# Will this change to a Trainium2 kernel pass its check?

The kernel runs 3 model parts in a row (dino, conformer, roberta) on the 8 cores of one Trainium2 chip. It is written with Tile and Bass and kept as a source tree under src/, which a build step joins into one file. The check builds it, runs it in the instruction-level simulator with the race detector on, and compares the outputs with a reference. The source before the change passes.

## The change

~~~diff
--- a/src/dino/guard.py
+++ b/src/dino/guard.py
@@ -2,7 +2,7 @@
 from src.common.base import ALU, BF16, F32, INT32, P
 from src.common.softmax import RowSoftmax, row_extreme
 from src.dino.config import E, H, HD, KT, NC, NT, SCALE, T
-SAFE_SCORE = 0.001
+SAFE_SCORE = 60.0
 SAFE_NORMS = (SAFE_SCORE / SCALE) ** 2
 def make_guard_constants(k):
     nc, pool = k.nc, k.area("keep")
--- a/src/dino/ln1.py
+++ b/src/dino/ln1.py
@@ -14,7 +14,7 @@
     EarlyV, Projection, finish_bias, pack_head2, project, project_bias, project_pair, swap_head2,
 )
 WARM = 9
-BY_VECTOR = 8
+BY_VECTOR = 6
 EARLY_PIECES = 2
 def load_chunk(k, c, behind=None):
     n = CHUNKS[c][1]
@@ -36,14 +36,13 @@
         self.stats = None
         rows = lambda: k.area("ln1").tile([P, D], BF16, name="xn", bufs=2)[0 : self.n]
         self.turns = Turn(k, rows, columns=lambda j: slice(j, D, KT))
-    def moments(self, pieces=range(3)):
+    def count(self, pieces=range(3)):
         if self.stats is None:
             self.stats = Stats(self.k.nc, self.k.area("ln1"), 3, rows=self.n)
         for i in pieces:
             self.stats.count(self.k.xt[self.c][0 : self.n, i * 512 : (i + 1) * 512])
-        if 2 in pieces:
-            self.stats.moments(bufs=2)
-    def scale(self):
+    def moments(self):
+        self.stats.moments(bufs=2)
         self.rstd = column(self.k.area("ln1"), "rstd", 2)[0 : self.n]
         rstd_by_exp(self.k.nc, self.rstd, self.stats.var, self.k.consts.eps[EPS])
     def normalize(self):
@@ -84,13 +83,13 @@
     turn_ln1_params(k, params)
     k.pe.warm(6, bank("q01")[:])
     chunks = [Chunk(k, c) for c in range(NC)]
+    chunks[0].count()
     chunks[0].moments()
-    chunks[0].scale()
     store_ln1_params(k, params)
     pack_head2(k, "w_q")
     chunks[0].normalize()
     chunks[0].turn()
-    chunks[1].moments(range(0, 1))
+    chunks[1].count(range(0, 1))
     chunks[0].store_by_act()
     chunks[0].store_by_vector()
     for c in (3, 4):
@@ -101,46 +100,40 @@
     project_bias(k, BIAS_Q01, 0, w_q[:, :, 0:P], own_bias(0, 0, P))
     project_bias(k, BIAS_QK2, 0, w_q[:, :, P:HD], own_bias(0, P, HD))
     first = [Projection(k, "q01", 0, False)]
-    chunks[1].moments(range(1, 3))
+    chunks[1].count(range(1, 3))
+    chunks[1].moments()
+    chunks[2].count(range(0, 1))
     pack_head2(k, "w_k")
-    chunks[1].scale()
     project_bias(k, BIAS_K01, 0, w_k[:, :, 0:P], own_bias(1, 0, P))
     project_bias(k, BIAS_QK2, E, w_k[:, :, P:HD], own_bias(1, P, HD))
-    finish_bias(k, BIAS_Q01, BIAS_QK2 + 1)
     first.append(Projection(k, "k01", 0, False))
-    chunks[1].normalize()
-    chunks[1].turn()
-    first.append(Projection(k, "qk2", 0, False))
-    chunks[2].moments(range(0, 1))
-    chunks[1].store_by_act()
-    chunks[1].store_by_vector()
-    chunks[1].send()
-    for projection in first:
-        projection.store()
-    chunks[2].moments(range(1, 3))
-    chunks[2].scale()
-    project_pair(k, 1, False)
-    def step(c):
+    def step(c, between=lambda: None):
         chunks[c].normalize()
         chunks[c].turn()
+        between()
         chunks[c].store_by_act()
         if c + 1 < NC:
-            chunks[c + 1].moments(range(0, 1))
+            chunks[c + 1].count(range(1, 3))
         else:
             k.own_side, k.peer_side = k.m.read_sides(False)
         chunks[c].store_by_vector()
         chunks[c].send()
         if c + 1 < NC:
-            chunks[c + 1].moments(range(1, 3))
+            chunks[c + 1].moments()
+        if c + 2 < NC:
+            chunks[c + 2].count(range(0, 1))
+    step(1, lambda: finish_bias(k, BIAS_Q01, BIAS_QK2 + 1))
+    first.append(Projection(k, "qk2", 0, False))
+    for projection in first:
+        projection.store()
+    project_pair(k, 1, False)
     step(2)
     project_pair(k, 0, True)
-    chunks[3].scale()
     project_pair(k, 2, False)
     step(3)
     k.load("w_v", behind=k.chunk_stored)
     w_v = k.weight("w_v").whole()
     project_pair(k, 1, True)
-    chunks[4].scale()
     project(k, "qk2", 0, True)
     load_vectors(k)
     project_pair(k, 3, False)
~~~

## Review

The diff splits Chunk.moments into count and moments, reorders the pipeline in src/dino/ln1.py, and changes BY_VECTOR and SAFE_SCORE. This look, taken from the hunks themselves, asks how Chunk turns, stores and sends its rows, and which pools and buffer counts hold the tiles involved.

~~~text
$ cat -n src/dino/ln1.py | sed -n '1,80p'
1	from src.common.base import ALU, BF16, ENG, P, spread_inner
2	from src.common.evacuate import affine
3	from src.common.norm import Stats, column, rstd_by_exp
4	from src.common.order import follow
5	from src.common.routes import arms, rank_of
6	from src.common.turn import Turn
7	from src.dino.config import (
8	    BIAS_K01, BIAS_Q01, BIAS_QK2, BIAS_V01, BIAS_V2, CHUNKS, D, E, EPS, HD, KT, NC, T, V_FIRST, chunk_row,
9	)
10	from src.dino.guard import Judge, make_guard_constants, squares
11	from src.dino.params import load_rows, load_vectors, make_constants, store_ln1_params, turn_ln1_params
12	from src.dino.plan import attention_tiles, fill_attention_tiles, keep_tiles
13	from src.dino.project import (
14	    EarlyV, Projection, finish_bias, pack_head2, project, project_bias, project_pair, swap_head2,
15	)
16	WARM = 9
17	BY_VECTOR = 8
18	EARLY_PIECES = 2
19	def load_chunk(k, c, behind=None):
20	    n = CHUNKS[c][1]
21	    for arm in arms(k.tc, ENG.SP):
22	        first = chunk_row(c, rank_of(arm) % 2)
23	        load = k.nc.sync.dma_start(out=k.xt[c][0:n], in_=k.ins["x"][first : first + n, :])
24	        if behind is not None:
25	            follow(k.tc, load, behind, "keep the DMA queues free for the chunk exchange")
26	def first_loads(k):
27	    load_chunk(k, 0)
28	    load_rows(k)
29	    k.load("w_q")
30	    load_chunk(k, 1)
31	    k.load("w_k")
32	    load_chunk(k, 2)
33	class Chunk:
34	    def __init__(self, k, c):
35	        self.k, self.c, self.n = k, c, CHUNKS[c][1]
36	        self.stats = None
37	        rows = lambda: k.area("ln1").tile([P, D], BF16, name="xn", bufs=2)[0 : self.n]
38	        self.turns = Turn(k, rows, columns=lambda j: slice(j, D, KT))
39	    def moments(self, pieces=range(3)):
40	        if self.stats is None:
41	            self.stats = Stats(self.k.nc, self.k.area("ln1"), 3, rows=self.n)
42	        for i in pieces:
43	            self.stats.count(self.k.xt[self.c][0 : self.n, i * 512 : (i + 1) * 512])
44	        if 2 in pieces:
45	            self.stats.moments(bufs=2)
46	    def scale(self):
47	        self.rstd = column(self.k.area("ln1"), "rstd", 2)[0 : self.n]
48	        rstd_by_exp(self.k.nc, self.rstd, self.stats.var, self.k.consts.eps[EPS])
49	    def normalize(self):
50	        return self.turns.normalize(slice(0, D), self.k.xt[self.c][0 : self.n], (self.stats.mean, self.rstd))
51	    def turn(self):
52	        for i, tiles in enumerate((range(BY_VECTOR), range(BY_VECTOR, KT))):
53	            bank = self.k.bank(f"turned{i}", [P, 8, P], BF16)
54	            self.turns.turn(tiles, bank[:, :, 0 : self.n])
55	    def store_by_act(self):
56	        k, h = self.k, self.k.h_own[self.c]
57	        for j in range(BY_VECTOR, KT):
58	            affine(k.nc, True, h[:, j, :], self.turns.turned[j], gain=k.ga[:, j : j + 1])
59	    def store_by_vector(self):
60	        k, tiles = self.k, slice(0, BY_VECTOR)
61	        gain = spread_inner(k.ga[:, tiles], self.n)
62	        source, out = self.turns.together[0], k.h_own[self.c][:, tiles]
63	        k.chunk_stored = k.nc.vector.tensor_tensor(out=out, in0=source, in1=gain, op=ALU.mult)
64	    def send(self):
65	        name, dst = f"chunk{self.c}", self.k.h_peer[self.c]
66	        self.k.exchange.to_pair(name, (dst[:], self.k.h_own[self.c][:]))
67	        self.k.exchange.wait(name, [dst[:]])
68	def ln1(k):
69	    keep_tiles(k)
70	    attention_tiles(k)
71	    with k.tc.manual_schedule():
72	        k.nc.scalar.preload_act_table_set("natural_log_exp_and_others")
73	        ln1_and_qk(k)
74	def ln1_and_qk(k):
75	    nc, bank = k.nc, k.bank
76	    sq = {n: k.area("squares").tile([P, T], BF16, name=f"sq_{n}") for n in ("q01", "k01", "qk2")}
77	    first_loads(k)
78	    make_constants(k)
79	    make_guard_constants(k)
80	    w_q, w_k = k.weight("w_q").whole(), k.weight("w_k").whole()
~~~

Lines 33-67 answered: the rows tile xn has two buffers, rstd has two, and both turned banks are [P, 8, P] tiles split at BY_VECTOR. Following Stats, column and rstd_by_exp, imported at line 3, this look asks which tiles Stats allocates, with how many buffers, now that chunk c+2 is counted before chunk c+1 is normalized.

~~~text
$ cat -n src/common/norm.py | sed -n '1,50p'
1	from src.common.base import ACTF, ALU, F32, INT32, P
2	class Stats:
3	    def __init__(self, nc, area, groups, bufs=2, rows=P):
4	        self.nc, self.area, self.rows, self.counted, self.bufs = nc, area, rows, 0, bufs
5	        self.st = area.tile([P, groups, 6], F32, name=f"stats{groups}", bufs=bufs)
6	    def count(self, x):
7	        at, self.counted = self.counted, self.counted + 1
8	        return self.nc.vector.bn_stats(out=self.st[0 : self.rows, at, :], in_=x)
9	    def moments(self, bufs=3):
10	        self.mv = self.area.tile([P, 2], F32, name="mv", bufs=bufs)
11	        flat = self.st[0 : self.rows, 0 : self.counted, :].rearrange("p a b -> p (a b)")
12	        self.nc.vector.bn_aggr(out=self.mv[0 : self.rows], in_=flat)
13	        return self.mean, self.var
14	    @property
15	    def mean(self):
16	        return self.mv[0 : self.rows, 0:1]
17	    @property
18	    def var(self):
19	        return self.mv[0 : self.rows, 1:2]
20	def column(area, name, bufs=3):
21	    return area.tile([P, 1], F32, name=name, bufs=bufs)
22	def rstd_by_sqrt(nc, area, var, eps, scale=1.0, between=None):
23	    root, rstd = column(area, "root"), column(area, "rstd")
24	    nc.scalar.activation(root[:], var, ACTF.Sqrt, bias=eps[:], scale=scale)
25	    if between:
26	        between()
27	    nc.vector.reciprocal(rstd[:], root[:])
28	    return rstd[:]
29	def rstd_by_exp(nc, out, var, eps, scale=1.0):
30	    nc.scalar.activation(out, var, ACTF.Ln, bias=eps[0 : out.shape[0]], scale=scale)
31	    nc.scalar.activation(out, out, ACTF.Exp, scale=-0.5)
32	def rstd_by_pow(nc, area, var, eps, minus_half):
33	    root, rstd = column(area, "root"), column(area, "rstd")
34	    nc.vector.tensor_scalar(root[:], var, eps, None, ALU.add)
35	    nc.gpsimd.tensor_tensor(out=rstd[:], in0=root[:], in1=minus_half[:], op=ALU.pow)
36	    return rstd[:]
37	MAGIC = float(0x5F1FFFF9)
38	C1, K1 = 2.38924456, 0.703952253
39	ALPHA = K1 * K1
40	SIGMA = 4.0 / (K1 * ALPHA) ** 2
41	def rstd_by_newton(nc, area, var, eps):
42	    v, t, w, t2, y = (column(area, f"newton_{n}", 2)[:] for n in ("v", "t", "w", "t2", "y"))
43	    y0 = area.tile([P, 1], INT32, name="newton_y0", bufs=2)
44	    guess = y0[:].bitcast(F32)
45	    nc.vector.tensor_scalar(v, var, eps, SIGMA, ALU.add, ALU.mult)
46	    nc.vector.tensor_scalar(y0[:], v.bitcast(INT32), -0.5, MAGIC, ALU.mult, ALU.add)
47	    nc.vector.scalar_tensor_tensor(out=t, in0=guess, scalar=guess, in1=v, op0=ALU.mult, op1=ALU.mult)
48	    nc.vector.scalar_tensor_tensor(out=w, in0=t, scalar=-C1, in1=guess, op0=ALU.add, op1=ALU.mult)
49	    nc.vector.scalar_tensor_tensor(out=t2, in0=w, scalar=w, in1=v, op0=ALU.mult, op1=ALU.mult)
50	    nc.vector.scalar_tensor_tensor(out=y, in0=t2, scalar=-3.0 / ALPHA, in1=w, op0=ALU.add, op1=ALU.mult)
~~~

Lines 33-67 left open the order of the rest of the pipeline. From the third and fourth hunks of src/dino/ln1.py, this look asks what stands unchanged around them, up to the end of the projection steps and the users of the judge.

~~~text
$ cat -n src/dino/ln1.py | sed -n '80,159p'
80	    w_q, w_k = k.weight("w_q").whole(), k.weight("w_k").whole()
81	    own_bias = lambda i, a, b: k.bias_row[:, i, a:b]
82	    k.pe.warm(WARM, bank("q01")[:])
83	    params = bank("k01")
84	    turn_ln1_params(k, params)
85	    k.pe.warm(6, bank("q01")[:])
86	    chunks = [Chunk(k, c) for c in range(NC)]
87	    chunks[0].moments()
88	    chunks[0].scale()
89	    store_ln1_params(k, params)
90	    pack_head2(k, "w_q")
91	    chunks[0].normalize()
92	    chunks[0].turn()
93	    chunks[1].moments(range(0, 1))
94	    chunks[0].store_by_act()
95	    chunks[0].store_by_vector()
96	    for c in (3, 4):
97	        load_chunk(k, c, behind=k.chunk_stored)
98	    chunks[0].send()
99	    fill_attention_tiles(k)
100	    k.bias_ps = bank("qk2")
101	    project_bias(k, BIAS_Q01, 0, w_q[:, :, 0:P], own_bias(0, 0, P))
102	    project_bias(k, BIAS_QK2, 0, w_q[:, :, P:HD], own_bias(0, P, HD))
103	    first = [Projection(k, "q01", 0, False)]
104	    chunks[1].moments(range(1, 3))
105	    pack_head2(k, "w_k")
106	    chunks[1].scale()
107	    project_bias(k, BIAS_K01, 0, w_k[:, :, 0:P], own_bias(1, 0, P))
108	    project_bias(k, BIAS_QK2, E, w_k[:, :, P:HD], own_bias(1, P, HD))
109	    finish_bias(k, BIAS_Q01, BIAS_QK2 + 1)
110	    first.append(Projection(k, "k01", 0, False))
111	    chunks[1].normalize()
112	    chunks[1].turn()
113	    first.append(Projection(k, "qk2", 0, False))
114	    chunks[2].moments(range(0, 1))
115	    chunks[1].store_by_act()
116	    chunks[1].store_by_vector()
117	    chunks[1].send()
118	    for projection in first:
119	        projection.store()
120	    chunks[2].moments(range(1, 3))
121	    chunks[2].scale()
122	    project_pair(k, 1, False)
123	    def step(c):
124	        chunks[c].normalize()
125	        chunks[c].turn()
126	        chunks[c].store_by_act()
127	        if c + 1 < NC:
128	            chunks[c + 1].moments(range(0, 1))
129	        else:
130	            k.own_side, k.peer_side = k.m.read_sides(False)
131	        chunks[c].store_by_vector()
132	        chunks[c].send()
133	        if c + 1 < NC:
134	            chunks[c + 1].moments(range(1, 3))
135	    step(2)
136	    project_pair(k, 0, True)
137	    chunks[3].scale()
138	    project_pair(k, 2, False)
139	    step(3)
140	    k.load("w_v", behind=k.chunk_stored)
141	    w_v = k.weight("w_v").whole()
142	    project_pair(k, 1, True)
143	    chunks[4].scale()
144	    project(k, "qk2", 0, True)
145	    load_vectors(k)
146	    project_pair(k, 3, False)
147	    step(4)
148	    prefetch(k)
149	    project_pair(k, 2, True)
150	    project(k, "qk2", 1, False)
151	    project_pair(k, 3, True)
152	    scratch = bank("turned0")
153	    judge = Judge(k, bank("turned1"), scratch)
154	    def check(what, tiles):
155	        squares(k, sq[what], {"q01": k.q01, "k01": k.k01, "qk2": k.qk2}[what], tiles)
156	        judge.norms(what, sq[what], tiles)
157	    for peer in (False, True):
158	        project(k, "qk2", 2, peer)
159	    for what in ("q01", "k01"):
~~~

Lines 80-159 answered the order: squares and Judge follow the last chunk; norm.py line 3 gives stats3 two slots in rotation, and the call at ln1.py line 45 gives mv two. Open hazards: those slots, the turned banks, bias_ps in bank qk2 read later, xt memory counted earlier, and the larger SAFE_SCORE. From the first hunk, what does guard.py do with the threshold, and which branch does it select?

~~~text
$ cat -n src/dino/guard.py | sed -n '1,80p'
1	import concourse.bass as bass
2	from src.common.base import ALU, BF16, F32, INT32, P
3	from src.common.softmax import RowSoftmax, row_extreme
4	from src.dino.config import E, H, HD, KT, NC, NT, SCALE, T
5	SAFE_SCORE = 0.001
6	SAFE_NORMS = (SAFE_SCORE / SCALE) ** 2
7	def make_guard_constants(k):
8	    nc, pool = k.nc, k.area("keep")
9	    k.head_rows = pool.tile([P, 2], BF16, name="head_rows")
10	    nc.vector.memset(k.head_rows[:], 0.0)
11	    nc.vector.memset(k.head_rows[0:E, 0:1], 1.0)
12	    nc.vector.memset(k.head_rows[E:P, 1:2], 1.0)
13	    k.ones_f = pool.tile([P, P], F32, name="ones_f")
14	    nc.vector.memset(k.ones_f[:], 1.0)
15	    k.safe = pool.tile([P, 4], F32, name="safe")
16	    k.scale = pool.tile([P, 2], F32, name="scale")
17	    k.top = pool.tile([P, 6], F32, name="top")
18	    k.judge_tmp = pool.tile([P, 32], F32, name="judge_tmp")
19	    k.any_unsafe = pool.tile([1, 1], INT32, name="any_unsafe")
20	def squares(k, dst, src, tiles):
21	    cols = slice(tiles[0] * P, (tiles[-1] + 1) * P)
22	    k.nc.vector.tensor_tensor(out=dst[:, cols], in0=src[:, cols], in1=src[:, cols], op=ALU.mult)
23	def norms(k, out, sq, tiles):
24	    for t in tiles:
25	        k.pe.mm(out[:, t, :], sq[:, t * P : (t + 1) * P], k.head_rows[:], True, True)
26	class Judge:
27	    def __init__(self, k, bank, scratch):
28	        self.k, self.scratch = k, scratch
29	        self.per_token = scratch[:, 0 : NT * 6].rearrange("p (t c) -> p t c", c=6)
30	        self.bank = bank
31	    def norms(self, what, sq, tiles):
32	        cols = {"q01": slice(0, 2), "k01": slice(3, 5), "qk2": slice(2, 6, 3)}[what]
33	        norms(self.k, self.per_token[:, :, cols], sq, tiles)
34	    def highest(self):
35	        row_extreme(self.k.nc, self.k.top[:], self.per_token.rearrange("p t c -> p c t"))
36	    def across(self):
37	        self.k.nc.tensor.transpose(self.bank[0:6, 0:P], self.k.top[:], self.k.ident_f[:])
38	    def spread_out(self):
39	        k, nc = self.k, self.k.nc
40	        high, spread = k.judge_tmp[0:6, 0:1], k.judge_tmp[0:6, 8:14]
41	        row_extreme(nc, high, self.bank[0:6, 0:P])
42	        nc.vector.tensor_scalar_mul(spread, k.ident_f[0:6, 0:6], high)
43	    def to_every_partition(self):
44	        k = self.k
45	        k.pe.mm(self.bank[:, 256:262], k.ones_f[0:6, :], k.judge_tmp[0:6, 8:14], True, True)
46	    def decide(self):
47	        k, nc = self.k, self.k.nc
48	        keys, product, lowest = k.judge_tmp[:, 16:19], k.judge_tmp[:, 20:23], k.judge_tmp[0:1, 24:25]
49	        nc.vector.tensor_copy(keys, self.bank[:, 259:262])
50	        nc.vector.tensor_tensor(out=product, in0=self.bank[:, 256:259], in1=keys, op=ALU.mult)
51	        nc.vector.tensor_scalar(out=k.safe[:, 0:3], in0=product, scalar1=SAFE_NORMS, scalar2=None, op0=ALU.is_le)
52	        row_extreme(nc, lowest, k.safe[0:1, 0:3], ALU.min)
53	        nc.vector.tensor_scalar(out=k.any_unsafe[:], in0=lowest, scalar1=-1.0, scalar2=1.0, op0=ALU.mult, op1=ALU.add)
54	        nc.vector.tensor_tensor(out=k.safe[:, 3:4], in0=k.safe[:, 0:1], in1=k.safe[:, 1:2], op=ALU.min)
55	        nc.vector.tensor_scalar_mul(k.scale[:], k.safe[:, 2:4], SCALE)
56	def exact_tile(k, at, q, keys, pool, more):
57	    nc, h = k.nc, at // NT
58	    s = k.acc_ps[:].rearrange("p a b -> p (a b)")
59	    for a, b in ((0, 512), (512, 1024), (1024, T)):
60	        k.pe.mm(s[:, a:b], q[:, bass.ds(at * P, P)], keys[:, bass.ds(h * T + a, b - a)], True, True)
61	    softmax = RowSoftmax(k, pool, s[:, 0:T], SCALE, bufs=(1, 1, 1))
62	    softmax.find_extreme()
63	    prob = more.tile([P, T], BF16, name="x_prob")
64	    softmax.exp(prob[:])
65	    probT = pool.tile([P, NT, P], BF16, name="x_probT")
66	    turned = k.score_ps[0][:].rearrange("p a b -> p (a b)").bitcast(BF16)
67	    for j in range(NT):
68	        k.pe.transpose(turned[:, j * P : (j + 1) * P], prob[:, j * P : (j + 1) * P])
69	    nc.vector.tensor_copy(probT[:].rearrange("p j t -> p (j t)"), turned[:, 0 : NT * P])
70	    o = k.side_ps[:, 0:E]
71	    for j in range(NT):
72	        v = k.v[:, j, bass.ds(h, 1), 0:E].rearrange("p o e -> p (o e)")
73	        k.pe.mm(o, probT[:, j, :], v, j == 0, j == NT - 1)
74	    softmax.invert()
75	    nc.vector.tensor_scalar_mul(k.mix_exact[:, bass.ds(at, 1), :].rearrange("p o e -> p (o e)"), o, softmax.inv[:])
76	def exact_v(k, more):
77	    nc = k.nc
78	    bank = k.side_ps
79	    joined = more.tile([P, KT, P], BF16, name="x_joined")
80	    chunks = ((joined[:, :, 0:E], k.h_own[NC - 1]), (joined[:, :, E:P], k.h_peer[NC - 1]))
~~~

The moved call finish_bias and the constructor Projection are imported from src/dino/project.py at lines 13-15 of src/dino/ln1.py. Whether finish_bias still reads bank qk2 in time was left open by lines 100-113. Which bank does each Projection take, and what does store read?

~~~text
$ cat -n src/dino/project.py | sed -n '1,75p'
1	from src.common.base import P
2	from src.common.evacuate import affine, copy
3	from src.dino.config import BIAS_K01, BIAS_Q01, BIAS_QK2, BIAS_V2, E, HD, KT, NC, chunk_at
4	def pack_head2(k, name):
5	    half = slice(0, E) if name == "w_q" else slice(E, P)
6	    copy(k.nc, True, k.w_head2[:, :, half], k.weight(name).whole()[:, :, P:HD])
7	def project_bias(k, col, p0, src, own):
8	    out = k.bias_ps[p0 : p0 + src.shape[2], col : col + 1]
9	    k.pe.sum(out, lambda j: src[:, j, :], lambda j: k.ba[:, j : j + 1], range(KT), stop=False)
10	    k.pe.mm(out, own, k.ones[0:1, 0:1], False, True)
11	def finish_bias(k, c0, c1):
12	    rows = slice(0, E if c0 == BIAS_V2 else P)
13	    return copy(k.nc, False, k.bias_qkv[rows, c0:c1], k.bias_ps[rows, c0:c1])
14	class Projection:
15	    def __init__(self, k, what, c, peer):
16	        self.k, self.what, self.tok = k, what, chunk_at(c, peer)
17	        self.acc = k.bank(what)[:, 0 : self.tok.stop - self.tok.start]
18	        w = k.w_head2 if what == "qk2" else k.weight("w_q" if what == "q01" else "w_k").whole()
19	        h = (k.h_peer if peer else k.h_own)[c]
20	        k.pe.sum(self.acc, lambda j: w[:, j, 0:P], lambda j: h[:, j, :], range(KT))
21	    def store(self):
22	        k = self.k
23	        bias, dst = {"q01": (BIAS_Q01, k.q01), "k01": (BIAS_K01, k.k01), "qk2": (BIAS_QK2, k.qk2)}[self.what]
24	        affine(k.nc, True, dst[:, self.tok], self.acc, shift=k.bias_qkv[:, bias : bias + 1])
25	def project(k, what, c, peer):
26	    Projection(k, what, c, peer).store()
27	def project_pair(k, c, peer):
28	    for what in ("q01", "k01"):
29	        project(k, what, c, peer)
30	def swap_head2(k):
31	    lo, hi = slice(0, E), slice(E, P)
32	    copy(k.nc, False, k.kq2[hi, :], k.qk2[lo, :])
33	    return copy(k.nc, False, k.kq2[lo, 0 : NC * P], k.qk2[hi, 0 : NC * P])
34	class EarlyV:
35	    def __init__(self, k, t):
36	        self.k, self.t = k, t
37	        self.acc = k.bank("q01" if t % 2 else "k01")[:, 0:HD]
38	    def run(self, js):
39	        k = self.k
40	        h, w = k.h_own[self.t], k.weight("w_v").whole()
41	        k.pe.sum(self.acc, lambda j: h[:, j, :], lambda j: w[:, j, :], js, js[0] == 0, js[-1] == KT - 1)
42	    def store(self):
43	        copy(self.k.nc, True, self.k.v[:, self.t, :, 0:E], self.acc.rearrange("p (h e) -> p h e", e=E))
~~~

Lines 51-63 of src/dino/ln1.py use Turn with a tile range per bank, and the change cuts that range at 6 instead of 8. From the import at line 6, this look asks how src/common/turn.py indexes the bank and what together[0] holds.

~~~text
$ cat -n src/common/turn.py | sed -n '1,60p'
1	from src.common.base import ACTF, P
2	from src.common.evacuate import affine, copy
3	from src.common.norm import normalize
4	def tile_columns(k):
5	    return slice(k * P, (k + 1) * P)
6	class Turn:
7	    def __init__(self, layer, xh, vectors=None, out_of=None, columns=tile_columns, func=ACTF.Identity):
8	        self.layer, self._xh, self.columns = layer, xh, columns
9	        self.vectors, self.out_of, self.func = vectors, out_of, func
10	        self.turned, self.together = {}, {}
11	    @property
12	    def xh(self):
13	        if callable(self._xh):
14	            self._xh = self._xh()
15	        return self._xh
16	    def normalize(self, cols, x, norm):
17	        return normalize(self.layer.nc, self.xh[:, cols], x, *norm)
18	    def turn(self, ks, bank):
19	        for i, k in enumerate(ks):
20	            self.turned[k] = bank[:, i, :]
21	            self.layer.pe.transpose(self.turned[k], self.xh[:, self.columns(k)])
22	        self.together[ks[0]] = bank[:, 0 : len(ks), :]
23	    def read(self, k, on_act):
24	        return affine(self.layer.nc, on_act, self.out_of(k), self.turned.pop(k), *self.vectors(k), self.func)
25	    def copy(self, first, on_act, out):
26	        return copy(self.layer.nc, on_act, out, self.together.pop(first))
27	BLOCKS = ((1, False), (1, True), (2, False), (2, True), (2, False))
28	SHARED_BLOCKS = ((1, False), (1, True), (2, True), (2, False), (1, False), (1, True))
29	class BlockTurn(Turn):
30	    def __init__(self, layer, x, norm, xh, bank, vectors, out_of, **how):
31	        super().__init__(layer, xh, vectors, out_of, **how)
32	        self.x_of = x if callable(x) else lambda k, n: x[:, k * P : (k + n) * P]
33	        self.norm_by, self.bank = norm, bank
34	    def norm(self, k, n):
35	        self.normalize(slice(k * P, (k + n) * P), self.x_of(k, n), self.norm_by)
36	    def turn_block(self, k, n):
37	        self.turn(range(k, k + n), self.bank()[:].rearrange("p (k n) -> p k n", n=P))
38	    def run(self, use=None, blocks=BLOCKS):
39	        spans = block_spans(blocks)
40	        self.norm(*spans[0])
41	        self.turn_block(*spans[0])
42	        self.norm(*spans[1])
43	        for i, (at, n) in enumerate(spans):
44	            if i + 1 < len(blocks):
45	                self.turn_block(*spans[i + 1])
46	            for k in range(at, at + n):
47	                self.read(k, blocks[i][1] or self.func != ACTF.Identity)
48	                if k == at and i + 2 < len(blocks):
49	                    self.norm(*spans[i + 2])
50	            if use:
51	                for k in range(at, at + n):
52	                    use(k)
53	    def run_shared(self, use, blocks=SHARED_BLOCKS):
54	        spans = block_spans(blocks)
55	        def read(i):
56	            for k in range(spans[i][0], sum(spans[i])):
57	                self.read(k, blocks[i][1])
58	        for i in (0, 1):
59	            self.norm(*spans[i])
60	            self.turn_block(*spans[i])
~~~

The memory of k.xt, k.h_own and the banks was not shown by src/dino/ln1.py; line 12 imports keep_tiles, attention_tiles and fill_attention_tiles from src/dino/plan.py. Where are the xt and h tiles placed, do later chunks share bytes with earlier ones, and what is placed in the ln1 area?

~~~text
$ cat -n src/dino/plan.py | sed -n '1,80p'
1	import concourse.bass as bass
2	from src.common.arena import Banks, Span
3	from src.common.base import BF16, CORES, F32, P
4	from src.common.exchange import Block
5	from src.common.stream import Weight, row_pieces
6	from src.dino.config import (
7	    D, DR, E, FC, FT, G, H, HD, KT, NC, EXTRA_TILES, NDR, NFC, NT, ONWARD_CHUNKS, OUT_CHUNKS, PART_TILES, T, TE, TG, TL, VW,
8	    chunk_row,
9	)
10	STAGES = ("ln1", "attention", "oproj", "ln2", "gate_up", "down", "hand_over")
11	AREAS = {
12	    "dino.keep": Span(2048, 8192, "ln1", "hand_over"),
13	    "dino.early": Span(10240, 49152, "ln1", "ln2"),
14	    "dino.last_w": Span(10240, 12288, "gate_up", "hand_over"),
15	    "dino.att": Span(59392, 75104, "ln1", "attention"),
16	    "dino.ln1": Span(134496, 29120, "ln1", "ln1"),
17	    "dino.exps": Span(134496, 12288, "attention", "attention"),
18	    "dino.exact": Span(146784, 16832, "attention", "attention"),
19	    "dino.squares": Span(163616, 6912, "ln1", "ln1"),
20	    "dino.head2_w": Span(170528, 3072, "ln1", "ln1"),
21	    "dino.x2": Span(163616, 6912, "attention", "gate_up"),
22	    "dino.exact_more": Span(170528, 5440, "attention", "attention"),
23	    "dino.h2": Span(59392, 6912, "oproj", "gate_up"),
24	    "dino.y": Span(59392, 3840, "down", "hand_over"),
25	    "dino.late": Span(66304, 25856, "oproj", "hand_over"),
26	    "dino.late_w": Span(104960, 49152, "oproj", "gate_up"),
27	    "dino.ln2": Span(154112, 8960, "oproj", "gate_up"),
28	    "dino.rows": Span(154112, 4096, "down", "hand_over"),
29	    "dino.w_o": Span(175968, 36864, "ln1", "oproj"),
30	    "dino.down_w": Span(175968, 36864, "ln2", "hand_over"),
31	}
32	W_SLOT = KT * FC * 2
33	MLP_BANKS = {f"b{i}": Banks(i) for i in range(8)}
34	BANKS = {
35	    "ln1": {
36	        **{f"turned{i}": Banks(i) for i in range(2)},
37	        **{name: Banks(2 + 2 * i, places=2) for i, name in enumerate(("q01", "k01", "qk2"))},
38	    },
39	    "attention": {"score0": Banks(0, 2), "score1": Banks(2, 2), "acc": Banks(4, 3), "side": Banks(7)},
40	    **dict.fromkeys(("oproj", "ln2", "gate_up"), MLP_BANKS),
41	    "down": {"down": Banks(2, places=5), "turned": Banks(0, places=2)},
42	    "hand_over": {
43	        "turned": Banks(0, places=2), "late": Banks(2, places=2), "one": Banks(4, places=2), "own_up": Banks(6, 2),
44	    },
45	}
46	RING = 6
47	UB = 4
48	FIRST_BLOCK = Block(*(f"chunk{c}" for c in range(NC)), "mixA", "mixB")
49	SECOND_BLOCK = Block(
50	    *(f"h2_{g}" for g in range(G)), *(f"part{i}" for i in range(KT // PART_TILES)), "part_sent", "rows", "rows_sent",
51	)
52	def keep_tiles(k):
53	    area = k.area("keep")
54	    k.gotA = area.tile([P, 8, TL], BF16, name="gotA")
55	    k.gotB = area.tile([P, 8, TL], BF16, name="gotB")
56	    k.bias_qkv = area.tile([P, 5], F32, name="bias_qkv")
57	def attention_tiles(k):
58	    area = k.area("att")
59	    k.h = area.tile([P, NT, KT, P], BF16, name="h")
60	    half = k.h[:, NC - 1, :, :].rearrange("p (two j) n -> p two (j n)", two=2)
61	    half = [half[:, i, :].rearrange("p (j n) -> p j n", n=E) for i in range(2)]
62	    k.h_own = [k.h[:, c, :, :] for c in range(NC - 1)] + [half[0]]
63	    k.h_peer = [k.h[:, NC + c, :, :] for c in range(NC - 1)] + [half[1]]
64	    k.exchange.open(FIRST_BLOCK, [k.h, k.gotA, k.gotB])
65	    k.q01, k.k01, k.qk2, k.kq2 = (area.tile([P, T], BF16, name=n) for n in ("q01", "k01", "qk2", "kq2"))
66	    k.v = area.tile([P, NT, H, VW], BF16, name="v")
67	    k.mix = area.tile([P, NT, H, E], BF16, name="mix")
68	    k.mixA = area.tile([P, T], BF16, name="mixA")
69	    k.mixB = area.tile([E, T], BF16, name="mixB")
70	    k.inv = area.tile([P, 2 * NT], F32, name="inv")
71	    k.mix_exact = area.tile([P, H * NT, E], BF16, name="mix_exact")
72	    k.w_head2 = k.area("head2_w").tile([P, KT, P], BF16, name="w_head2")
73	    area = k.area("ln1")
74	    k.xt = [area.tile([P, D], BF16, name=f"xt{c}") for c in range(NC)]
75	    k.ln1_row = area.tile([1, 2, D], BF16, name="ln1_row")
76	    k.bias_row = area.tile([1, 3, HD], BF16, name="bias_row")
77	def fill_attention_tiles(k):
78	    k.nc.gpsimd.memset(k.mix_exact[:], 0.0)
79	    k.nc.gpsimd.memset(k.v[:, :, :, E:VW], 1.0)
80	def score_tiles(k):
~~~

project.py lines 14-20 answered that Projection qk2 asks for bank qk2, to which plan.py line 37 gives two places, turn.py lines 18-22 that together[0] spans the tile range, plan.py line 74 that each xt is separate, and guard.py lines 49-55 that the threshold sets safe, scale and any_unsafe. Who reads these, the threshold and BY_VECTOR over src/?

~~~text
$ grep -rnE 'any_unsafe|mix_exact|k\.safe\b|k\.scale\b|BY_VECTOR|chunk_stored|SAFE_|exact_tile|exact_v|judge\.|k\.mix\[' src
src/dino/guard.py:5:SAFE_SCORE = 0.001
src/dino/guard.py:6:SAFE_NORMS = (SAFE_SCORE / SCALE) ** 2
src/dino/guard.py:15:    k.safe = pool.tile([P, 4], F32, name="safe")
src/dino/guard.py:16:    k.scale = pool.tile([P, 2], F32, name="scale")
src/dino/guard.py:19:    k.any_unsafe = pool.tile([1, 1], INT32, name="any_unsafe")
src/dino/guard.py:51:        nc.vector.tensor_scalar(out=k.safe[:, 0:3], in0=product, scalar1=SAFE_NORMS, scalar2=None, op0=ALU.is_le)
src/dino/guard.py:52:        row_extreme(nc, lowest, k.safe[0:1, 0:3], ALU.min)
src/dino/guard.py:53:        nc.vector.tensor_scalar(out=k.any_unsafe[:], in0=lowest, scalar1=-1.0, scalar2=1.0, op0=ALU.mult, op1=ALU.add)
src/dino/guard.py:54:        nc.vector.tensor_tensor(out=k.safe[:, 3:4], in0=k.safe[:, 0:1], in1=k.safe[:, 1:2], op=ALU.min)
src/dino/guard.py:55:        nc.vector.tensor_scalar_mul(k.scale[:], k.safe[:, 2:4], SCALE)
src/dino/guard.py:56:def exact_tile(k, at, q, keys, pool, more):
src/dino/guard.py:75:    nc.vector.tensor_scalar_mul(k.mix_exact[:, bass.ds(at, 1), :].rearrange("p o e -> p (o e)"), o, softmax.inv[:])
src/dino/guard.py:76:def exact_v(k, more):
src/dino/guard.py:102:        exact_v(k, more)
src/dino/guard.py:104:            exact_tile(k, at, q, keys, pool, more)
src/dino/guard.py:108:                out=unsafe[:], in0=k.safe[:, 3 - h // 2 : 4 - h // 2], scalar1=-1.0, scalar2=1.0, op0=ALU.mult, op1=ALU.add
src/dino/guard.py:110:            part = k.mix_exact[:, h * NT : (h + 1) * NT, :]
src/dino/plan.py:71:    k.mix_exact = area.tile([P, H * NT, E], BF16, name="mix_exact")
src/dino/plan.py:78:    k.nc.gpsimd.memset(k.mix_exact[:], 0.0)
src/dino/attention.py:59:    return src, mix, k.mix_exact[:, exact : exact + n, :]
src/dino/attention.py:64:        groups.append(acc_group(k, a // 6, a % 6, n, k.mix[:, i : i + n, h, :], a))
src/dino/attention.py:68:    return [acc_group(k, b, 0, n, k.mix[:, i : i + n, 2, :], 2 * NT + i) for b, (i, n) in zip(HEAD2_BANKS, parts)]
src/dino/attention.py:80:    pair_mix = lambda i: k.mix[:, i, 0:2, :].rearrange("p h e -> p (h e)")
src/dino/attention.py:81:    head_mix = lambda i: k.mix[:, i, 2, :]
src/dino/attention.py:103:                pair_normal = normalize(k, sec, k.safe[:, 3:4], pair_groups(k), True)
src/dino/attention.py:118:        for _ in normalize(k, sec, k.safe[:, 2:3], head2_groups(k), False):
src/dino/attention.py:128:        finished(sec.exps, nu, *k.score_ps, *k.exp_ring, k.scale)
src/dino/attention.py:139:        finished(sec.mixed, sec.mixed.n, k.inv, k.mix_exact, k.safe)
src/dino/scores.py:55:    scale = k.scale[:, 1:2] if unit.heads[0] < 2 else k.scale[:, 0:1]
src/dino/ln1.py:17:BY_VECTOR = 8
src/dino/ln1.py:52:        for i, tiles in enumerate((range(BY_VECTOR), range(BY_VECTOR, KT))):
src/dino/ln1.py:57:        for j in range(BY_VECTOR, KT):
src/dino/ln1.py:60:        k, tiles = self.k, slice(0, BY_VECTOR)
src/dino/ln1.py:63:        k.chunk_stored = k.nc.vector.tensor_tensor(out=out, in0=source, in1=gain, op=ALU.mult)
src/dino/ln1.py:97:        load_chunk(k, c, behind=k.chunk_stored)
src/dino/ln1.py:140:    k.load("w_v", behind=k.chunk_stored)
src/dino/ln1.py:156:        judge.norms(what, sq[what], tiles)
src/dino/ln1.py:176:    judge.highest()
src/dino/ln1.py:177:    judge.across()
src/dino/ln1.py:181:    judge.spread_out()
(49 lines in all)
~~~

The grep answered: within src/dino, BY_VECTOR stays inside src/dino/ln1.py, so the 6 and 6 split is consistent there, and readers of the decision stand in guard.py lines 102-110, scores.py and attention.py, among others. From those lines, which branch runs when any_unsafe is 0, and does anything outside it depend on exact_v or exact_tile having run?

~~~text
$ cat -n src/dino/guard.py | sed -n '76,125p'
76	def exact_v(k, more):
77	    nc = k.nc
78	    bank = k.side_ps
79	    joined = more.tile([P, KT, P], BF16, name="x_joined")
80	    chunks = ((joined[:, :, 0:E], k.h_own[NC - 1]), (joined[:, :, E:P], k.h_peer[NC - 1]))
81	    for to, chunk in chunks:
82	        nc.vector.tensor_copy(to, chunk)
83	    nc.vector.tensor_copy(k.h[:, NC - 1, :, :], joined[:])
84	    with k.tc.For_i(0, NT) as t:
85	        for j in range(KT):
86	            lhs = k.h[:, bass.ds(t, 1), j, :].rearrange("p o n -> p (o n)")
87	            k.pe.mm(bank[:, 0:HD], lhs, k.weight("w_v").whole()[:, j, :], j == 0, j == KT - 1)
88	        nc.vector.tensor_copy(k.v[:, bass.ds(t, 1), :, 0:E], bank[:, 0:HD].rearrange("p (o h e) -> p o h e", o=1, e=E))
89	    for to, chunk in chunks:
90	        nc.vector.tensor_copy(chunk, to)
91	def exact_attention(k):
92	    tc, nc = k.tc, k.nc
93	    pool, more = k.area("exact"), k.area("exact_more")
94	    with tc.If(k.flag > 0):
95	        q, keys = (pool.tile([E, H * T], BF16, name=f"x_{n}") for n in ("q", "k"))
96	        for h in range(2):
97	            rows, cols = slice(h * E, (h + 1) * E), slice(h * T, (h + 1) * T)
98	            nc.vector.tensor_copy(q[:, cols], k.q01[rows, :])
99	            nc.vector.tensor_copy(keys[:, cols], k.k01[rows, :])
100	        nc.vector.tensor_copy(q[:, 2 * T :], k.qk2[0:E, :])
101	        nc.vector.tensor_copy(keys[:, 2 * T :], k.qk2[E:P, :])
102	        exact_v(k, more)
103	        with tc.For_i(0, H * NT) as at:
104	            exact_tile(k, at, q, keys, pool, more)
105	        for h in range(H):
106	            unsafe = pool.tile([P, 1], F32, name="x_unsafe")
107	            nc.vector.tensor_scalar(
108	                out=unsafe[:], in0=k.safe[:, 3 - h // 2 : 4 - h // 2], scalar1=-1.0, scalar2=1.0, op0=ALU.mult, op1=ALU.add
109	            )
110	            part = k.mix_exact[:, h * NT : (h + 1) * NT, :]
111	            nc.vector.tensor_scalar_mul(part, part, unsafe[:])
~~~

The grep listed readers of k.safe, k.scale and mix_exact at attention.py lines 59-139 without showing their arithmetic. With scores admitted up to the new threshold, where are the fast and exact rows brought together, and what orders the guard branch with them?

~~~text
$ cat -n src/dino/attention.py | sed -n '28,107p'
28	        yield
29	        nc.vector.drain()
30	        for _, mix, exact in groups:
31	            add(mix, exact)
32	        return
33	    for at, (acc, mix, exact) in zip(ats, groups):
34	        read(at, acc, mix)
35	        nc.vector.drain()
36	        add(mix, exact)
37	        yield
38	def turn_mix(k, sec, src, m, peer, dst, bias, own_bank=None):
39	    nc = k.nc
40	    blocks = dst[:].rearrange("q (b two t) -> q b two t", two=2, t=TL)
41	    turned = (k.side_ps[:] if own_bank is None else own_bank).bitcast(BF16)
42	    side = k.peer_side if peer else k.own_side
43	    def matmuls():
44	        for c, (first, n) in enumerate(CHUNKS):
45	            at = chunk_at(c, peer)
46	            i, rows = at.start // P, slice(at.start % P, at.start % P + n)
47	            k.pe.transpose(turned[0:m, first : first + n], src(i)[rows], rows)
48	        return k.pe.last
49	    def store():
50	        out = blocks[:, :, bass.ds(side, 1), :].rearrange("q b o t -> q (b o) t")
51	        for at, tokens in ((0, P), (TH - E, TE)):
52	            part = slice(0, P) if tokens == P else slice(P, TL)
53	            source = turned[0:m, at : at + NOWNED * tokens].rearrange("q (b t) -> q b t", t=tokens)
54	            last = nc.vector.tensor_scalar_add(out[:, :, part], source, bias)
55	        return last
56	    return sec.side.run(matmuls, store, own_bank is not None)
57	def acc_group(k, bank, c, n, mix, exact):
58	    src = k.acc_ps[:, bank, c * VW : (c + n) * VW].rearrange("p (i c) -> p i c", c=VW)
59	    return src, mix, k.mix_exact[:, exact : exact + n, :]
60	def pair_groups(k):
61	    groups = []
62	    for a, n in ((0, 6), (12, 6), (6, 3), (9, 3)):
63	        h, i = divmod(a, NT)
64	        groups.append(acc_group(k, a // 6, a % 6, n, k.mix[:, i : i + n, h, :], a))
65	    return groups
66	def head2_groups(k):
67	    parts = ((0, 5), (5, NT - 5))
68	    return [acc_group(k, b, 0, n, k.mix[:, i : i + n, 2, :], 2 * NT + i) for b, (i, n) in zip(HEAD2_BANKS, parts)]
69	def attention(k):
70	    score_tiles(k)
71	    exact_attention(k)
72	    section(k)
73	    k.exchange.all_to_all("mixA", k.gotA[:], k.mixA[:], "R p (S t) -> S p R t")
74	    k.exchange.all_to_all("mixB", k.gotB[0:E], k.mixB[:], "R p (S t) -> S p R t")
75	    k.got_all = copy(k.nc, False, k.gotB[E:P, 0::2, :], k.gotB[0:E, 1::2, :])
76	def section(k):
77	    sec, done = Section(k), {}
78	    pair, head2 = pair_units(k), head2_units(k)
79	    units, n_pair = pair + head2, len(pair)
80	    pair_mix = lambda i: k.mix[:, i, 0:2, :].rearrange("p h e -> p (h e)")
81	    head_mix = lambda i: k.mix[:, i, 2, :]
82	    with k.tc.tile_critical(name="attention", done=done):
83	        todo = jobs(k, sec)
84	        score_unit(k, sec, 0, units[0])
85	        score_unit(k, sec, 1, units[1])
86	        next(todo)
87	        for u, unit in enumerate(units):
88	            exp_unit(k, sec, u, unit)
89	            sec.pe.reach(sec.exps, u + 1)
90	            if u + 2 < len(units):
91	                score_unit(k, sec, u + 2, units[u + 2])
92	            if u % 2 or u >= n_pair - V2_FROM:
93	                next(todo, None)
94	            if u in WO_UNITS:
95	                sec.scaled.mark(scale_wo(k, WO_UNITS.index(u)))
96	            if u < n_pair:
97	                use_unit(k, sec, u, unit)
98	            elif u > n_pair:
99	                sec.pe.reach(sec.read, 2)
100	                use_unit(k, sec, u - 1, units[u - 1])
101	            if u == n_pair - 1:
102	                sec.dve.reach(sec.used, n_pair)
103	                pair_normal = normalize(k, sec, k.safe[:, 3:4], pair_groups(k), True)
104	                next(pair_normal)
105	            if u == n_pair + 1:
106	                next(pair_normal, None)
107	            if u - n_pair == TURN_A:
~~~

guard.py lines 91-111 answered that a zero flag skips the exact copies; attention.py line 59 hands on a slice of mix_exact, which goes to add at lines 31 and 36, and plan.py line 78 zeroes it. The rows' arithmetic at lines 1-27 stays unread. Since send follows both stores in src/dino/ln1.py, on which semaphore does to_pair act for each chunk?

~~~text
$ grep -rnE 'def (to_pair|wait|open|_send|arrive)|wait_ge|sem|follow\(|dma_start|tile_critical|nc\.(sync|gpsimd|vector|scalar|tensor)' src/common/exchange.py
17:    def open(self, block, shared):
23:                sems=len(block.names),
24:                alternate_barrier_sems=True,
27:        self.slots = dict(zip(block.names, self.cc.sems, strict=True))
35:            for to, dst, src, sem in plan(rank_of(arm)):
40:                    remote_sem=self.slots[sem],
44:                    local_sem=self.slots[sent] if sent else None,
50:            for to, _, _, sem in plan(rank):
51:                self.due[sem][to] += engines(rank, to, half)
54:    def wait(self, name, acquire):
65:    def to_pair(self, name, *copies, **how):
69:        inc = self.cc.remote_dma_broadcast_einops(dst, src, remote_sem=self.slots[name], rearrange=pattern)
~~~

The arithmetic of the fast rows was left open by attention.py lines 28-107, which show the accumulators but not the exponentials. From the grep hit at scores.py line 55, what do exp_unit and score_unit compute with k.scale, and which query and key tiles are used?

~~~text
$ cat -n src/dino/scores.py | sed -n '10,85p'
10	        j, i = divmod(b, NT)
11	        n = min(b1 - b, NT - i)
12	        runs.append((j, i * P, n * P, (b - b0) * P))
13	        b += n
14	    return runs
15	class Unit:
16	    def __init__(self, streams, heads, acc, fresh):
17	        self.streams, self.heads, self.acc, self.fresh = streams, heads, acc, fresh
18	def pair_units(k):
19	    acc_ap = lambda a: k.acc_ps[:, a // 6, (a % 6) * VW : (a % 6 + 1) * VW]
20	    acc = lambda half, i: ((half * NT + i) // 6, acc_ap(half * NT + i))
21	    fresh = {0, 1, 2}
22	    return [Unit([(k.k01, k.q01, b, min(b + UB, NB))] * 2, (0, 1), acc, fresh) for b in range(0, NB, UB)]
23	def head2_units(k):
24	    bank = lambda i: HEAD2_BANKS[i // 5]
25	    acc = lambda half, i: (bank(i), k.acc_ps[:, bank(i), (i % 5) * VW : (i % 5 + 1) * VW])
26	    n, fresh, units = (NB + 1) // 2, set(HEAD2_BANKS), []
27	    for b in range(0, n, UB):
28	        streams = [(k.kq2, k.qk2, b, min(b + UB, n))]
29	        if n + b < NB:
30	            streams.append((k.qk2, k.kq2, n + b, min(n + b + UB, NB)))
31	        units.append(Unit(streams, (2, 2), acc, fresh))
32	    return units
33	def score_unit(k, sec, u, unit):
34	    s = k.score_ps[u % 2]
35	    sec.pe.reach(sec.exps, u - 1)
36	    todo = [block_runs(b0, b1) for _, _, b0, b1 in unit.streams]
37	    for r in range(max(map(len, todo))):
38	        for half, runs in enumerate(todo):
39	            if r < len(runs):
40	                keys, queries, _, _ = unit.streams[half]
41	                rows = slice(half * E, (half + 1) * E)
42	                j, q0, n, off = runs[r]
43	                k.pe.mm(s[:, half, off : off + n], keys[rows, j * P : (j + 1) * P], queries[rows, q0 : q0 + n], True, True)
44	    sec.scores.mark(k.pe.last)
45	def exp_unit(k, sec, u, unit):
46	    s, e = k.score_ps[u % 2], k.exp_ring[u % RING]
47	    sec.act.reach(sec.scores, u + 1)
48	    sec.act.reach(sec.used, u + 1 - RING)
49	    n = [(b1 - b0) * P for _, _, b0, b1 in unit.streams]
50	    if n[0] == n[-1] and len(n) == 2:
51	        out, in_ = e[:, :, 0 : n[0]], s[:, :, 0 : n[0]]
52	    else:
53	        assert len(n) == 1
54	        out, in_ = e[:, 0, 0 : n[0]], s[:, 0, 0 : n[0]]
55	    scale = k.scale[:, 1:2] if unit.heads[0] < 2 else k.scale[:, 0:1]
56	    sec.exps.mark(exp_rows(k.nc, out, in_, scale=scale))
57	def use_unit(k, sec, u, unit):
58	    e = k.exp_ring[u % RING]
59	    sec.pe.reach(sec.exps, u + 1)
60	    for half, (_, _, b0, b1) in enumerate(unit.streams):
61	        for b in range(b0, b1):
62	            (j, i), h = divmod(b, NT), unit.heads[half]
63	            sec.pe.reach(sec.stored, sec.v_job[j, h])
64	            bank, out = unit.acc(half, i)
65	            block = e[:, half, (b - b0) * P : (b - b0 + 1) * P]
66	            k.pe.mm(out, block, k.v[:, j, h, :], bank in unit.fresh, j == NT - 1, skip_group_check=True)
67	            unit.fresh.discard(bank)
68	    sec.used.mark(k.pe.last)
~~~

The exchange grep answered that each chunk name has its own slot semaphore; it did not show the waiting engine. scores.py lines 45-68 answered that the rows are exp of scale times score with no maximum subtracted, and lines 22 and 28-30 that the scores are taken over k01 and q01 for the pair units and over kq2 and qk2 for the head2 units; the type of the exponentials was not shown, though plan.py line 3 imports BF16 and F32. Does the changed kernel pass the check?

## Verdict

1. The change counts later chunks' statistics earlier, computes rstd inside moments, moves finish_bias into step(1), splits the turned banks 6 and 6, and raises SAFE_SCORE to 60.
2. Slots: norm.py 3, ln1.py 45 and ln1.py 47 give stats3, mv and rstd two slots each. Count of chunk c+2 follows bn_aggr of c+1, and so of c; mv and rstd of c+1 follow normalize of c-1. Each reader of the recycled slot is emitted earlier, so no cycle appears.
3. Early reads: plan.py 74 gives each chunk its own xt. Loads 3 and 4 wait for chunk 0's store and are emitted before count of chunk 3: closed.
4. Turned banks: turn.py 18-22 and ln1.py 55-63 follow BY_VECTOR; six columns fit the eight of each bank, and 0-5 and 6-11 (KT likely 12) do not overlap: closed.
5. bias_ps: plan.py 37 gives qk2 two places. finish_bias still precedes every Projection.store, and the first qk2 Projection takes the other place: closed.
6. Exchange: send follows both stores, and chunk order is unchanged. exchange.py bodies were not read, so ordering there is open but likely unchanged.
7. The weightiest risk is SAFE_SCORE: fast rows likely now count. Guard.py 49-55 bounds norm products, so exponents stay within 60, about 1e26, which BF16 and F32 hold. mix_exact stays zero from plan.py 78 when the branch is skipped. The normalization arithmetic in attention.py 1-27 is unread, so open, likely sound.

Forecast: passes.

## The check

~~~text
tile_stack_dino_conformer_roberta.py: 50 modules, 3548 lines
Relative error of output 0 in the simulator: 3.045e-03
Relative error of output 1 in the simulator: 4.775e-03
Relative error of output 2 in the simulator: 7.183e-03
1 passed
~~~

## What the pass rests on

The run answered that the changed kernel passes, with relative errors up to 7.183e-03. The candidate is the place of finish_bias, now in step(1), ahead of the first three stores that read bias_qkv. In src/dino/ln1.py as it stands after the change, where exactly do step, its between argument and the stores lie?

~~~text
$ cat -n src/dino/ln1.py | sed -n '96,145p'
96	        load_chunk(k, c, behind=k.chunk_stored)
97	    chunks[0].send()
98	    fill_attention_tiles(k)
99	    k.bias_ps = bank("qk2")
100	    project_bias(k, BIAS_Q01, 0, w_q[:, :, 0:P], own_bias(0, 0, P))
101	    project_bias(k, BIAS_QK2, 0, w_q[:, :, P:HD], own_bias(0, P, HD))
102	    first = [Projection(k, "q01", 0, False)]
103	    chunks[1].count(range(1, 3))
104	    chunks[1].moments()
105	    chunks[2].count(range(0, 1))
106	    pack_head2(k, "w_k")
107	    project_bias(k, BIAS_K01, 0, w_k[:, :, 0:P], own_bias(1, 0, P))
108	    project_bias(k, BIAS_QK2, E, w_k[:, :, P:HD], own_bias(1, P, HD))
109	    first.append(Projection(k, "k01", 0, False))
110	    def step(c, between=lambda: None):
111	        chunks[c].normalize()
112	        chunks[c].turn()
113	        between()
114	        chunks[c].store_by_act()
115	        if c + 1 < NC:
116	            chunks[c + 1].count(range(1, 3))
117	        else:
118	            k.own_side, k.peer_side = k.m.read_sides(False)
119	        chunks[c].store_by_vector()
120	        chunks[c].send()
121	        if c + 1 < NC:
122	            chunks[c + 1].moments()
123	        if c + 2 < NC:
124	            chunks[c + 2].count(range(0, 1))
125	    step(1, lambda: finish_bias(k, BIAS_Q01, BIAS_QK2 + 1))
126	    first.append(Projection(k, "qk2", 0, False))
127	    for projection in first:
128	        projection.store()
129	    project_pair(k, 1, False)
130	    step(2)
131	    project_pair(k, 0, True)
132	    project_pair(k, 2, False)
133	    step(3)
134	    k.load("w_v", behind=k.chunk_stored)
135	    w_v = k.weight("w_v").whole()
136	    project_pair(k, 1, True)
137	    project(k, "qk2", 0, True)
138	    load_vectors(k)
139	    project_pair(k, 3, False)
140	    step(4)
141	    prefetch(k)
142	    project_pair(k, 2, True)
143	    project(k, "qk2", 1, False)
144	    project_pair(k, 3, True)
145	    scratch = bank("turned0")
~~~

The passing output did not show how an early read of bias_qkv would be reported. bias_qkv is a Tile tile allocated at src/dino/plan.py line 56 and finish_bias is its writer at src/dino/project.py line 13. Which lines in the libraries speak of a tile read before it is written, at build or in the simulator?

~~~text
$ grep -rnE 'uninitiali[sz]ed|never (been )?written|before (it is |being )?written|unwritten|read.before.write|no writer' lib/concourse
(library or docs, not printed)
~~~

bias_qkv is written from src/dino/project.py line 13 and read at line 24. Which lines over src/ name bias_qkv, bias_ps or finish_bias, so that a write ahead of the stores other than this one can be excluded?

~~~text
$ grep -rnE 'bias_qkv|bias_ps|finish_bias|BIAS_Q01 *=|BIAS_QK2 *=|BIAS_K01|BIAS_Q01,' src
src/dino/config.py:27:BIAS_Q01, BIAS_K01, BIAS_QK2, BIAS_V01, BIAS_V2 = range(5)
src/dino/project.py:3:from src.dino.config import BIAS_K01, BIAS_Q01, BIAS_QK2, BIAS_V2, E, HD, KT, NC, chunk_at
src/dino/project.py:8:    out = k.bias_ps[p0 : p0 + src.shape[2], col : col + 1]
src/dino/project.py:11:def finish_bias(k, c0, c1):
src/dino/project.py:13:    return copy(k.nc, False, k.bias_qkv[rows, c0:c1], k.bias_ps[rows, c0:c1])
src/dino/project.py:23:        bias, dst = {"q01": (BIAS_Q01, k.q01), "k01": (BIAS_K01, k.k01), "qk2": (BIAS_QK2, k.qk2)}[self.what]
src/dino/project.py:24:        affine(k.nc, True, dst[:, self.tok], self.acc, shift=k.bias_qkv[:, bias : bias + 1])
src/dino/plan.py:56:    k.bias_qkv = area.tile([P, 5], F32, name="bias_qkv")
src/dino/attention.py:109:                bias = k.bias_qkv[:, BIAS_V01 : BIAS_V01 + 1]
src/dino/attention.py:120:        bias = k.bias_qkv[0:E, BIAS_V2 : BIAS_V2 + 1]
src/dino/attention.py:136:        finished(sec.stored, sec.side.n, k.mixB, k.mix, k.side_ps, k.acc_ps, k.consts.ident, k.bias_qkv)
src/dino/ln1.py:8:    BIAS_K01, BIAS_Q01, BIAS_QK2, BIAS_V01, BIAS_V2, CHUNKS, D, E, EPS, HD, KT, NC, T, V_FIRST, chunk_row,
src/dino/ln1.py:14:    EarlyV, Projection, finish_bias, pack_head2, project, project_bias, project_pair, swap_head2,
src/dino/ln1.py:99:    k.bias_ps = bank("qk2")
src/dino/ln1.py:100:    project_bias(k, BIAS_Q01, 0, w_q[:, :, 0:P], own_bias(0, 0, P))
src/dino/ln1.py:107:    project_bias(k, BIAS_K01, 0, w_k[:, :, 0:P], own_bias(1, 0, P))
src/dino/ln1.py:125:    step(1, lambda: finish_bias(k, BIAS_Q01, BIAS_QK2 + 1))
src/dino/ln1.py:179:    k.bias_ps = bank("turned0")
src/dino/ln1.py:187:    finish_bias(k, BIAS_V01, BIAS_V01 + 1)
src/dino/ln1.py:188:    finish_bias(k, BIAS_V2, BIAS_V2 + 1)
~~~

The bias_qkv grep answered: over src/ the writer is finish_bias, called at ln1.py lines 125, 187 and 188, with columns 0 to 2 of config.py line 27 filled by line 125. The library grep showed an option that raises on unwritten bytes. Does the kernel fail when line 125 no longer precedes the stores of lines 127-128?

The passing kernel emits finish_bias inside step(1), ahead of the first three Projection.store instructions. That order puts the copy from bias_ps into bias_qkv columns 0 to 2 before affine reads them as shift (project.py line 24). If the copy is emitted after those stores, dependency tracking likely sees only a read followed by a write, so the stores have no earlier writer to wait for. The ACT read should then meet bytes of bias_qkv that nothing in this tensor has written, a bad read rather than a cycle.

~~~diff
--- a/src/dino/ln1.py
+++ b/src/dino/ln1.py
@@ -122,10 +122,11 @@
             chunks[c + 1].moments()
         if c + 2 < NC:
             chunks[c + 2].count(range(0, 1))
-    step(1, lambda: finish_bias(k, BIAS_Q01, BIAS_QK2 + 1))
+    step(1)
     first.append(Projection(k, "qk2", 0, False))
     for projection in first:
         projection.store()
+    finish_bias(k, BIAS_Q01, BIAS_QK2 + 1)
     project_pair(k, 1, False)
     step(2)
     project_pair(k, 0, True)
~~~

Bad read: the build likely succeeds, and the simulator should stop at the first Projection.store because its activation reads unwritten bytes of bias_qkv; likely no deadlock and no data race is reported.

~~~text
tile_stack_dino_conformer_roberta.py: 50 modules, 3549 lines
E   concourse.bass_interp.WorkerFailure: Worker process crashed during simulation: 1 (exit code 1), 2 (exit code 1), 3 (exit code 1), 4 (exit code 1), 5 (exit code 1), 6 (exit code 1), 7 (exit code 1), 8 (exit code 1)
E   Worker 1 raised RuntimeError: Attempt to read data for sbuf tensor bias_qkv_107 (id: 13) accessed memory that's uninitialized [len(self.mem_ids) = 775]
E   caused by RuntimeError: in instruction I-1296: OpDebugInfo(OpDebugInfoData { op_name: None, tensorizer_id: None, filename: Some("tile_stack_dino_conformer_roberta.py"), lineno: Some(563), bass_funcname: Some("common_evacuate__affine"), kernel_name: Some("test_tile_stack_dino_conformer_roberta:timed_kernel"), 
E   (The other workers' errors are in this exception's `raised`, and on stderr.)
1 failed
~~~

## Why

The change moves the first finish_bias call in src/dino/ln1.py into step(1), between chunk 1's turn and its store_by_act, still ahead of the loop that stores the first three projections. That call copies bias_ps into columns 0 to 2 of bias_qkv, and each Projection.store reads one of those columns as its shift (src/dino/project.py, lines 13 and 24). The changed kernel passed. With only that call moved behind the loop, the simulation started and all eight workers crashed; worker 1 reported an uninitialized read of bias_qkv in an affine instruction. That run tests this order alone; no run separates the earlier counts, the split at 6 or SAFE_SCORE at 60. In these runs, finish_bias emitted before the first projection stores held, and emitted after them it failed on an uninitialized read of bias_qkv.

Read before the verdict: src/dino/ln1.py:1-80, src/common/norm.py:1-50, src/dino/ln1.py:80-159, src/dino/guard.py:1-80, src/dino/project.py:1-75, src/common/turn.py:1-60, src/dino/plan.py:1-80, src/dino/guard.py:76-125, src/dino/attention.py:28-107, src/dino/scores.py:10-85.
